# Will this change to a Trainium2 kernel pass its check?

The kernel runs 3 model parts in a row (unet, mamba780, pythia1b) on the 8 cores of one Trainium2 chip. It is written with Tile and Bass and kept as a source tree under src/, which a build step joins into one file. The check builds it, runs it in the instruction-level simulator with the race detector on, and compares the outputs with a reference. The source before the change passes.

## The change

~~~diff
--- a/src/mamba/conv.py
+++ b/src/mamba/conv.py
@@ -27,13 +27,12 @@
     pe, s = k.pe, k.sb
     pe.wait_ge(k.sem("mc.dv"), 2)
     for j in range(4):
-        for q in range(3):
-            at = LEFT - 3 + j + 128 * q
-            mm = pe.matmul(bank[32 * q : 32 * q + 32, 0:128], s["dpg"][:, j], s["uS"][:, 0, at : at + 128], start=(j == 0), stop=(j == 3), tile_position=(0, 32 * q))
+        at = LEFT - 3 + j
+        mm = pe.matmul(bank[0:32, 0:384], s["dpg"][:, j], s["uS"][:, 0, at : at + 384], start=(j == 0), stop=(j == 3), tile_position=(0, 0))
     mm.then_inc(k.sem("mc.pe"), 1)
 def share_send(k, bank):
     s, a, v, ac, dv = k.sb, k.act, k.dve, k.sem("mc.ac"), k.sem("mc.dv")
-    x, e, m = bank[0:96, 0:128], s["pga"][:], s["pgm"][:]
+    x, e, m = bank[0:32, 0:384], s["pga"][:], s["pgm"][:]
     a.wait_ge(k.sem("mc.pe"), 1)
     a.activation(e, x, ACT.Abs).then_inc(ac, 1)
     a.wait_ge(ac, 1)
@@ -48,5 +47,5 @@
     v.tensor_tensor(s["pgs"][:], x, m, ALU.mult).then_inc(dv, 1)
     k.pool.wait_ge(dv, 4)
     for b, name in enumerate(("putT", "getT")):
-        to_all(k, s[name][:], s["pgs"][b : 6 * SHARE : 2, :], "R (j c) t -> S (R c) (j t)", k.sem("mq.in"), k.sem("mg.l"), j=3)
+        to_all(k, s[name][:], s["pgs"][b : 2 * SHARE : 2, :], "R c t -> S (R c) t", k.sem("mq.in"), k.sem("mg.l"))
 
--- a/src/mamba/plan.py
+++ b/src/mamba/plan.py
@@ -19,17 +19,19 @@
 PLAN += pack("UA", 19456, [("wcol", (P, 10), BF), ("pick", (P, 112), BF)])
 PLAN += pack("UA", 2560, [("xrow", (LAST, CH), BF), ("xres", (P, 12, LAST), BF)])
 PLAN += pack("MA", 0, [("sq", (P, CHUNKS, 384), BF)])
+PLAN += pack("MA", 0, [("pga", (32, 384), F32), ("pgm", (32, 384), F32)])
 PLAN += pack("MA", 0, [("sz", (P, 3, MINE), BF), ("mg", (P, 3, MINE), BF), ("gT", (P, 3, 384), BF), ("sqj", (P, MINE), BF)])
 PLAN += pack("MA", 7680, [("Rb", (P, 384), F32), ("uS", (P, 4, 392), BF), ("valT", (P, 3, 384), BF), ("putT", (P, 384), BF), ("getT", (P, 384), BF)])
 PLAN += pack("MA", 16992, [
-    ("dg", (P, 12, 128), BF), ("dpg", (P, 4, 32), BF), ("pga", (96, 128), F32), ("pgm", (96, 128), F32), ("pgs", (96, 128), BF), ("dskip", (P, 3, 128), BF),
+    ("dg", (P, 12, 128), BF), ("dpg", (P, 4, 32), BF), ("dskip", (P, 3, 128), BF),
     ("mvrow", (17, 128), BF), ("trow", (4, 512), BF), ("tpg", (4, 2 * SHARE), BF), ("brow3", (1, 18), BF), ("gcol", (P, 17), F32), ("tapc", (P, 16), F32), ("b18", (P, 18), F32), ("skc", (P, 3), F32), ("rst", (P, 3), F32),
     ("dx", (P, 18), F32), ("dl", (P, 18), F32), ("dt", (P, 18), F32), ("da", (P, 18), F32), ("na", (P, 6), F32), ("nrl", (P, 18), F32),
     ("tot", (P, 18), F32), ("er", (P, 18), F32), ("de", (P, 18), F32), ("et", (P, 18), F32), ("ssq", (P, 3), F32),
     ("rs", (96, 3), F32), ("rs24", (24, 1), F32), ("pickx", (P, 112), F32),
     ("f2", (P, 12), F32), ("f3", (P, 6), F32)])
 PLAN += pack("UG", 12288, [("pb2", (P, CH), BF)])
-PLAN += pack("MA", 16992, [("rxs", (96, 3, 512), BF), ("vald3", (P, MINE), BF)])
+PLAN += pack("MA", 16992, [("rxs", (96, 3, 512), BF)])
+PLAN += pack("MW", 23552, [("vald3", (P, MINE), BF), ("pgs", (32, 384), BF)])
 FIRST = UNET_LOADS
 L_U, L_UX, L_KP, L_Z, L_ZX, L_O = range(FIRST, FIRST + 6)
 LOADS = FIRST + 6
~~~

## Review

The change moves pga, pgm, pgs and vald3 to other offsets and reshapes the share matmul to one 32-row bank span. What does src/mamba/plan.py place in each region, and at which offsets?

~~~text
$ cat -n src/mamba/plan.py | sed -n '1,80p'
1	from concourse import bass
2	from src.common.arena import pack
3	from src.common.kernel import BF, F32, P
4	from src.mamba.config import CH, CHUNKS, EXTRA, HEADS, INNER, LAST, MINE, ROWS, SHARE, STATE
5	from src.unet.plan import LOADS as UNET_LOADS
6	KC = CHUNKS + EXTRA
7	PLAN = pack("CONST", 4096, [("tri", (P, 128), F32), ("ones_f", (P, 128), F32), ("mask4", (P, 512), BF), ("mask_f", (P, 512), F32)])
8	PLAN += pack("MW", 0, [("wu", (P, KC, MINE), BF), ("wz", (P, KC, MINE), BF), ("wpg", (P, KC, 2 * SHARE), BF), ("wpi", (P, CHUNKS, 2 * SHARE), BF), ("wdt", (P, KC, HEADS), BF)])
9	PLAN += pack("CONST", 1632, [("tri_bf", (P, 128), BF), ("dah", (P, 18), BF), ("dal", (P, 18), BF), ("gT24", (P, 3, 32), BF)])
10	PLAN += pack("MO", 0, [("wor", (P, 3, CH), BF)])
11	PLAN += pack("UG", 0, [("rx", (ROWS, 3, CH), BF), ("r24", (96, 2, CH), BF), ("link", (P, 384), BF), ("put2", (P, 2, 128), BF), ("pb", (P, 2, CH), BF),
12	                       ("ssg24", (LAST, 8), F32), ("ssr", (96, 8, 3), F32)])
13	PLAN += pack("UG", 9216, [("yb", (P, 3, 512), BF)])
14	PLAN += pack("UG", 15360, [("p24", (96, 512), BF)])
15	PLAN += pack("MA", 7680, [("rb", (P, 3, CH), BF)])
16	PLAN += pack("UA", 6400, [
17	    ("E", (P, 18, 128), BF), ("vald", (P, 3, MINE), BF), ("vald2", (P, 2, MINE), BF), ("S1", (P, MINE), BF), ("S2", (P, MINE), BF),
18	    ("ysum", (P, 2, MINE), F32)])
19	PLAN += pack("UA", 19456, [("wcol", (P, 10), BF), ("pick", (P, 112), BF)])
20	PLAN += pack("UA", 2560, [("xrow", (LAST, CH), BF), ("xres", (P, 12, LAST), BF)])
21	PLAN += pack("MA", 0, [("sq", (P, CHUNKS, 384), BF)])
22	PLAN += pack("MA", 0, [("sz", (P, 3, MINE), BF), ("mg", (P, 3, MINE), BF), ("gT", (P, 3, 384), BF), ("sqj", (P, MINE), BF)])
23	PLAN += pack("MA", 7680, [("Rb", (P, 384), F32), ("uS", (P, 4, 392), BF), ("valT", (P, 3, 384), BF), ("putT", (P, 384), BF), ("getT", (P, 384), BF)])
24	PLAN += pack("MA", 16992, [
25	    ("dg", (P, 12, 128), BF), ("dpg", (P, 4, 32), BF), ("pga", (96, 128), F32), ("pgm", (96, 128), F32), ("pgs", (96, 128), BF), ("dskip", (P, 3, 128), BF),
26	    ("mvrow", (17, 128), BF), ("trow", (4, 512), BF), ("tpg", (4, 2 * SHARE), BF), ("brow3", (1, 18), BF), ("gcol", (P, 17), F32), ("tapc", (P, 16), F32), ("b18", (P, 18), F32), ("skc", (P, 3), F32), ("rst", (P, 3), F32),
27	    ("dx", (P, 18), F32), ("dl", (P, 18), F32), ("dt", (P, 18), F32), ("da", (P, 18), F32), ("na", (P, 6), F32), ("nrl", (P, 18), F32),
28	    ("tot", (P, 18), F32), ("er", (P, 18), F32), ("de", (P, 18), F32), ("et", (P, 18), F32), ("ssq", (P, 3), F32),
29	    ("rs", (96, 3), F32), ("rs24", (24, 1), F32), ("pickx", (P, 112), F32),
30	    ("f2", (P, 12), F32), ("f3", (P, 6), F32)])
31	PLAN += pack("UG", 12288, [("pb2", (P, CH), BF)])
32	PLAN += pack("MA", 16992, [("rxs", (96, 3, 512), BF), ("vald3", (P, MINE), BF)])
33	FIRST = UNET_LOADS
34	L_U, L_UX, L_KP, L_Z, L_ZX, L_O = range(FIRST, FIRST + 6)
35	LOADS = FIRST + 6
36	def _rows(dst, src):
37	    by = src.rearrange("(r q) n -> r q n", q=160)
38	    return [(dst[:, 0:8], src.rearrange("(r q) n -> q r n", q=160)[0:128])] + [(dst[:, 8 + h], by[:, 128 + h : 160 : 2]) for h in range(2)]
39	def _extra(dst, src):
40	    last = src[1408:1440].rearrange("(c h) n -> c h n", h=2)
41	    return [(dst[:, 10], src[1280:1408]), (dst[0:96, 11], src[1440:1536]), (dst[0:16, 12:14], last)]
42	def loads(k):
43	    mine = k.ins["mamba780_w_u"][:, bass.ds(k.rank(k.sp) * MINE, MINE)]
44	    return [[_rows(dst, src[0:1280]), _extra(dst, src)] for dst, src in ((k.sb["wu"], mine), (k.sb["wz"], k.ins["mamba780_w_z"]))]
45	def shared(k, eng, x):
46	    return [x[:, bass.ds(k.rank(eng) * SHARE + at, SHARE)] for at in (INNER, INNER + STATE)]
47	def shared_loads(k):
48	    out = []
49	    for b, src in enumerate(shared(k, k.pool, k.ins["mamba780_w_u"])):
50	        dst = k.sb["wpg"][:, :, SHARE * b : SHARE * b + SHARE]
51	        out += _rows(dst, src[0:1280]) + _extra(dst, src)
52	    return out
53	def dt_loads(k):
54	    dst, src = k.sb["wdt"], k.ins["mamba780_w_dt"]
55	    return _rows(dst, src[0:1280]) + _extra(dst, src)
56	def output_loads(k):
57	    by = k.ins["mamba780_w_o"].rearrange("(m p) n -> p m n", p=128)
58	    return [[(k.sb["wor"][:, m], by[:, m]) for m in range(3)]]
59	def vectors(k):
60	    s, ins = k.sb, {x: k.ins[f"mamba780_{x}"] for x in ("g_a", "taps", "dt_bias", "a_log", "skip", "g_o")}
61	    g, r = ins["g_a"], s["mvrow"]
62	    by = g[0:1280].rearrange("(r q) -> r q", q=160)
63	    out = [(r[0:8, :], by[:, 0:128], False)]
64	    out += [(r[8 + h : 9 + h, :].rearrange("o (r c) -> o r c", r=8), by[:, 128 + h : 160 : 2].unsqueeze(0), True) for h in range(2)]
65	    out += [(r[10:11, :], g[1280:1408].unsqueeze(0), False), (r[11:12, 0:96], g[1440:1536].unsqueeze(0), False)]
66	    out += [(r[12 + h : 13 + h, 0:16], g[1408 + h : 1440 : 2].unsqueeze(0), True) for h in range(2)]
67	    out += [(r[14:17, :], ins["g_o"].rearrange("(m p) -> m p", p=128), False)]
68	    mine = ins["taps"][:, bass.ds(k.rank(k.act) * MINE, MINE)]
69	    out += [(s["trow"][:, 0:384], mine, False)] + [(s["tpg"][:, SHARE * b : SHARE * b + SHARE], x, False) for b, x in enumerate(shared(k, k.act, ins["taps"]))]
70	    return out + [(s["brow3"][:, 6 * i : 6 * i + 6], ins[x].unsqueeze(0), False) for i, x in enumerate(("dt_bias", "a_log", "skip"))]
~~~

The change edits the share functions in src/mamba/conv.py. Which waits and increments surround share and share_send, and what does each function read and write?

~~~text
$ cat -n src/mamba/conv.py | sed -n '1,60p'
1	from src.common.exchange import to_all
2	from src.common.kernel import ACT, ALU
3	from src.mamba.config import SHARE
4	LEFT = 8
5	BANK = (1, 3, 4, 5)
6	READY = (4, 5, 6, 7)
7	def pad(k):
8	    k.dve.memset(k.sb["gT24"][:], 0.0)
9	    k.dve.memset(k.sb["uS"][:, :, 0:LEFT], 0.0).then_inc(k.sem("mc.dv"), 1)
10	def scale(k, x):
11	    v = k.dve
12	    v.wait_ge(k.sem("mn.dv"), 2)
13	    v.wait_ge(k.sem("mj.pe"), READY[x])
14	    v.tensor_tensor(k.sb["uS"][:, x, LEFT : LEFT + 384], k.ps[BANK[x]][:, 0:384], k.sb["Rb"][:], ALU.mult).then_inc(k.sem("mc.dv"), 1)
15	def taps(k, x):
16	    pe, s = k.pe, k.sb
17	    pe.wait_ge(k.sem("mc.dv"), 4 + x)
18	    for j in range(4):
19	        at = LEFT - 3 + j
20	        mm = pe.matmul(k.ps[BANK[x]][:, 0:384], s["dg"][:, 4 * (x - 1) + j], s["uS"][:, x, at : at + 384], start=(j == 0), stop=(j == 3))
21	    mm.then_inc(k.sem("mc.pe"), 1)
22	def activate(k, x):
23	    a, s = k.act, k.sb
24	    a.wait_ge(k.sem("mc.pe"), 1 + x)
25	    a.activation(s["valT"][:, x - 1], k.ps[BANK[x]][:, 0:384], ACT.Silu).then_inc(k.sem("mc.ac"), 1)
26	def share(k, bank):
27	    pe, s = k.pe, k.sb
28	    pe.wait_ge(k.sem("mc.dv"), 2)
29	    for j in range(4):
30	        for q in range(3):
31	            at = LEFT - 3 + j + 128 * q
32	            mm = pe.matmul(bank[32 * q : 32 * q + 32, 0:128], s["dpg"][:, j], s["uS"][:, 0, at : at + 128], start=(j == 0), stop=(j == 3), tile_position=(0, 32 * q))
33	    mm.then_inc(k.sem("mc.pe"), 1)
34	def share_send(k, bank):
35	    s, a, v, ac, dv = k.sb, k.act, k.dve, k.sem("mc.ac"), k.sem("mc.dv")
36	    x, e, m = bank[0:96, 0:128], s["pga"][:], s["pgm"][:]
37	    a.wait_ge(k.sem("mc.pe"), 1)
38	    a.activation(e, x, ACT.Abs).then_inc(ac, 1)
39	    a.wait_ge(ac, 1)
40	    a.activation(e, e, ACT.Exp, scale=-1.0).then_inc(ac, 1)
41	    a.wait_ge(ac, 2)
42	    a.activation(e, e, ACT.Ln, bias=1.0).then_inc(ac, 1)
43	    v.wait_ge(ac, 3)
44	    v.scalar_tensor_tensor(m, x, 0.0, e, ALU.min, ALU.subtract).then_inc(dv, 1)
45	    a.wait_ge(dv, 3)
46	    a.activation(m, m, ACT.Exp).then_inc(ac, 1)
47	    v.wait_ge(ac, 4)
48	    v.tensor_tensor(s["pgs"][:], x, m, ALU.mult).then_inc(dv, 1)
49	    k.pool.wait_ge(dv, 4)
50	    for b, name in enumerate(("putT", "getT")):
51	        to_all(k, s[name][:], s["pgs"][b : 6 * SHARE : 2, :], "R (j c) t -> S (R c) (j t)", k.sem("mq.in"), k.sem("mg.l"), j=3)
~~~

In plan.py pga and pgm now start region MA at 0, beside sq, sz, mg, gT and sqj, while pgs and vald3 go to region MW at 23552, beside the weights; conv.py shows mc.pe, mc.ac and mc.dv guarding the chain. Which lines of src/ touch these tiles?

~~~text
$ grep -rnE '"(sq|sz|mg|gT|sqj|pga|pgm|pgs|vald3|rxs|wpg|wpi|wdt|wu|wz|putT|getT)"' src
src/mamba/proj.py:6:    y, w = k.sb["yT"], k.sb["wu"]
src/mamba/proj.py:11:    y, w = k.sb["yT"], k.sb["wdt"]
src/mamba/proj.py:21:        mm = k.pe.matmul(bank[32 * g : 32 * g + 32, 0:384], k.sb["wpi"][:, ch], k.sb["yT"][:, ch],
src/mamba/proj.py:25:    whole(k, bank[:, 0:384], lambda ch: k.sb["wu"][:, ch, at : at + 128], lambda ch: k.sb["yT"][:, ch], k.sem("mj.pe"))
src/mamba/proj.py:27:    y, w = k.sb["yT"], k.sb["wz"]
src/mamba/norm.py:7:    y, sq = k.sb["yT"], k.sb["sq"]
src/mamba/norm.py:21:            mm = pe.matmul(bank[:, i : i + 1], s["sq"][:, ch, 128 * i : 128 * i + 128], s["wcol"][:, ch : ch + 1], start=(ch == 0), stop=(ch == 9))
src/mamba/rows.py:22:    k.act.copy(s["rxs"][:, i], bank[0:96, :]).then_inc(k.sem("mr.rx"), 1)
src/mamba/rows.py:44:        mm = pe.matmul(bank[:], s["gT"][:, m, 128 * i : 128 * i + 128], s["wor"][:, m, 512 * n : 512 * n + 512], start=(m == 0), stop=(m == 2))
src/mamba/rows.py:67:    v.scalar_tensor_tensor(s["yb"][0:96, i], bank[0:96, :], s["rs"][:, i : i + 1], s["rxs"][:, i], ALU.mult, ALU.add).then_inc(k.sem("mr.y"), 1)
src/mamba/gate.py:7:    k.act.activation(k.sb["sz"][:, c], bank[:, 0:MINE], ACT.Silu, scale=k.sb["rst"][:, c : c + 1]).then_inc(k.sem("mg.ac"), 1)
src/mamba/gate.py:18:    v.tensor_tensor(s["mg"][:, c], y, s["sz"][:, c], ALU.mult).then_inc(k.sem("mg.out"), 1)
src/mamba/gate.py:22:    a.activation(s["sqj"][:], s["mg"][:, c], ACT.Square, accum_out=s["ssq"][:, c : c + 1]).then_inc(k.sem("mg.sq"), 1)
src/mamba/gate.py:27:    turn_blocks(k, zip(columns(b, 3), columns(s["mg"][:, c], 3))).then_inc(k.sem("mg.pe"), 1)
src/mamba/gate.py:33:    v.tensor_tensor(s["gT"][:, :, 128 * c : 128 * c + 128], src, gain.to_broadcast([128, 3, 128]), ALU.mult).then_inc(k.sem("mg.t"), 1)
src/mamba/plan.py:8:PLAN += pack("MW", 0, [("wu", (P, KC, MINE), BF), ("wz", (P, KC, MINE), BF), ("wpg", (P, KC, 2 * SHARE), BF), ("wpi", (P, CHUNKS, 2 * SHARE), BF), ("wdt", (P, KC, HEADS), BF)])
src/mamba/plan.py:21:PLAN += pack("MA", 0, [("sq", (P, CHUNKS, 384), BF)])
src/mamba/plan.py:22:PLAN += pack("MA", 0, [("sz", (P, 3, MINE), BF), ("mg", (P, 3, MINE), BF), ("gT", (P, 3, 384), BF), ("sqj", (P, MINE), BF)])
src/mamba/plan.py:23:PLAN += pack("MA", 7680, [("Rb", (P, 384), F32), ("uS", (P, 4, 392), BF), ("valT", (P, 3, 384), BF), ("putT", (P, 384), BF), ("getT", (P, 384), BF)])
src/mamba/plan.py:25:    ("dg", (P, 12, 128), BF), ("dpg", (P, 4, 32), BF), ("pga", (96, 128), F32), ("pgm", (96, 128), F32), ("pgs", (96, 128), BF), ("dskip", (P, 3, 128), BF),
src/mamba/plan.py:32:PLAN += pack("MA", 16992, [("rxs", (96, 3, 512), BF), ("vald3", (P, MINE), BF)])
src/mamba/plan.py:44:    return [[_rows(dst, src[0:1280]), _extra(dst, src)] for dst, src in ((k.sb["wu"], mine), (k.sb["wz"], k.ins["mamba780_w_z"]))]
src/mamba/plan.py:50:        dst = k.sb["wpg"][:, :, SHARE * b : SHARE * b + SHARE]
src/mamba/plan.py:54:    dst, src = k.sb["wdt"], k.ins["mamba780_w_dt"]
src/mamba/conv.py:36:    x, e, m = bank[0:96, 0:128], s["pga"][:], s["pgm"][:]
src/mamba/conv.py:48:    v.tensor_tensor(s["pgs"][:], x, m, ALU.mult).then_inc(dv, 1)
src/mamba/conv.py:50:    for b, name in enumerate(("putT", "getT")):
src/mamba/conv.py:51:        to_all(k, s[name][:], s["pgs"][b : 6 * SHARE : 2, :], "R (j c) t -> S (R c) (j t)", k.sem("mq.in"), k.sem("mg.l"), j=3)
src/mamba/ssd.py:15:        mm = pe.matmul(bank[:, t], s["putT"][:, t], s["getT"][:, t])
src/mamba/ssd.py:36:        mm = pe.transpose(b5[:, 512 + 128 * c : 640 + 128 * c], s["putT"][:, 128 * c : 128 * c + 128], eye[:])
src/mamba/ssd.py:46:    v.tensor_tensor(heads(s["vald3"][:]), turned(k, 0), over(s["f3"], 0, HEAD), ALU.mult).then_inc(dv, 1)
src/mamba/ssd.py:59:    terms = ((0, s["vald3"][:]), (1, s["vald2"][:, 1])) if n == 2 else ((0, s["vald2"][:, 0]),)
src/mamba/ssd.py:77:    k.pe.matmul(bank[:, 0:MINE], k.sb["getT"][:, 128 * c : 128 * c + 128], k.sb[f"S{c}"][:]).then_inc(k.sem("ms.pe"), 1)
src/mamba/prep.py:77:    scaled(k, k.dve, "wu", range(10))
src/mamba/prep.py:78:    scaled(k, k.act, "wz", range(10))
src/mamba/prep.py:80:    repeated(k, k.sb["wu"], k.sb["wu"])
src/mamba/prep.py:83:    turned = s["wpg"][:].rearrange("p k (b c) -> p k c b", b=2)
src/mamba/prep.py:84:    pairs = s["wpi"][:].rearrange("p k (c b) -> p k c b", b=2)
src/mamba/prep.py:87:    for at, w, src, g in ((15, s["wdt"], s["wdt"], gain.to_broadcast([128, 10, 6])), (20, pairs, turned, gain4)):
src/mamba/prep.py:92:    repeated(k, k.sb["wz"], k.sb["wz"])
~~~

The pack calls use the regions MA, MW, UA, UG, MO and CONST. Which other plans pack into MA or MW?

~~~text
$ grep -rnE '"(MA|MW|UA|UG|MO)"|^MINE|^SHARE|^CH|^EXTRA|^HEADS|^LAST|^INNER|^STATE|^ROWS' src
src/mamba/config.py:2:HEADS, HEAD = 6, 64
src/mamba/config.py:3:MINE = HEADS * HEAD
src/mamba/config.py:4:LAST = 24
src/mamba/config.py:5:ROWS = 16
src/mamba/config.py:6:CHUNKS = 10
src/mamba/config.py:7:EXTRA = 4
src/mamba/config.py:9:SHARE = STATE // 8
src/mamba/plan.py:8:PLAN += pack("MW", 0, [("wu", (P, KC, MINE), BF), ("wz", (P, KC, MINE), BF), ("wpg", (P, KC, 2 * SHARE), BF), ("wpi", (P, CHUNKS, 2 * SHARE), BF), ("wdt", (P, KC, HEADS), BF)])
src/mamba/plan.py:10:PLAN += pack("MO", 0, [("wor", (P, 3, CH), BF)])
src/mamba/plan.py:11:PLAN += pack("UG", 0, [("rx", (ROWS, 3, CH), BF), ("r24", (96, 2, CH), BF), ("link", (P, 384), BF), ("put2", (P, 2, 128), BF), ("pb", (P, 2, CH), BF),
src/mamba/plan.py:13:PLAN += pack("UG", 9216, [("yb", (P, 3, 512), BF)])
src/mamba/plan.py:14:PLAN += pack("UG", 15360, [("p24", (96, 512), BF)])
src/mamba/plan.py:15:PLAN += pack("MA", 7680, [("rb", (P, 3, CH), BF)])
src/mamba/plan.py:16:PLAN += pack("UA", 6400, [
src/mamba/plan.py:19:PLAN += pack("UA", 19456, [("wcol", (P, 10), BF), ("pick", (P, 112), BF)])
src/mamba/plan.py:20:PLAN += pack("UA", 2560, [("xrow", (LAST, CH), BF), ("xres", (P, 12, LAST), BF)])
src/mamba/plan.py:21:PLAN += pack("MA", 0, [("sq", (P, CHUNKS, 384), BF)])
src/mamba/plan.py:22:PLAN += pack("MA", 0, [("sz", (P, 3, MINE), BF), ("mg", (P, 3, MINE), BF), ("gT", (P, 3, 384), BF), ("sqj", (P, MINE), BF)])
src/mamba/plan.py:23:PLAN += pack("MA", 7680, [("Rb", (P, 384), F32), ("uS", (P, 4, 392), BF), ("valT", (P, 3, 384), BF), ("putT", (P, 384), BF), ("getT", (P, 384), BF)])
src/mamba/plan.py:24:PLAN += pack("MA", 16992, [
src/mamba/plan.py:31:PLAN += pack("UG", 12288, [("pb2", (P, CH), BF)])
src/mamba/plan.py:32:PLAN += pack("MA", 16992, [("rxs", (96, 3, 512), BF), ("vald3", (P, MINE), BF)])
src/mamba/ssd.py:5:STATE_DV, STATE_PE, COPIED_DV = {2: 5, 1: 7}, {2: 4, 1: 7}, {2: 9, 1: 12}
src/pythia/config.py:2:CHUNKS = CH // 128
src/pythia/config.py:13:ROWS = (("g_a", 16), ("b_a", 16), ("g_m", 16), ("b_m", 16), ("b_q", 2), ("b_k", 2), ("b_up", 8), ("b_o", 2), ("b_down", 2), ("b_v", 2))
src/pythia/plan.py:7:PLAN += pack("MA", 0, [("kp", (P, TOK, HEAD), BF)])
src/pythia/plan.py:9:PLAN += [("wdown", (P, UP, 2048), BF, "MW", 0), ("pwo", (P, 2, 2048), BF, "MW", 32768)]
src/pythia/plan.py:11:PLAN += pack("UA", 1280, [("y2row", (TOK, 2048), BF)])
src/pythia/plan.py:12:PLAN += pack("UA", 6400, [
src/pythia/plan.py:18:PLAN += pack("MA", 0, [("rv", (P, 8, 2 * TOK), F32), ("po", (P, CHUNKS, TOK), F32), ("ysl", (P, 2, TOK), F32),
src/unet/config.py:2:MINE = CH // 8
src/unet/config.py:3:CHUNKS = 10
src/unet/plan.py:7:    ("groups_f", (P, 512), F32, "UA", 14944),
src/unet/plan.py:16:    ("gA", (P, CHUNKS, POS), BF, "UG", 0),
src/unet/plan.py:17:    ("gB", (P, CHUNKS, POS), BF, "UG", 10240),
src/unet/plan.py:18:    ("xt", (P, 4, MINE), BF, "UA", 0),
src/unet/plan.py:19:    ("x0", (P, 512), BF, "UA", 1280),
src/unet/plan.py:20:    ("x1", (P, 128), BF, "UA", 2304),
src/unet/plan.py:21:    ("xn0", (P, 512), F32, "UA", 2560),
src/unet/plan.py:22:    ("xn1", (P, 128), F32, "UA", 4608),
(67 lines in all)
~~~

In MW, vald3 lies at 23552 to 24320 and pgs at 24320 to 25088; kp and rv of src/pythia/plan.py start MA at 0 and wdown starts MW at 0. What are their sizes and load numbers?

~~~text
$ cat -n src/pythia/plan.py | sed -n '1,70p'
1	from src.common.arena import pack
2	from src.common.kernel import BF, F32, P
3	from src.mamba.plan import L_KP, LOADS as MAMBA_LOADS
4	from src.pythia.config import CHUNKS, HEAD, NROWS, OWN, TOK, UP
5	PLAN = pack("PK", 0, [("kT", (P, 2, TOK, 128), BF), ("pwq", (P, CHUNKS, HEAD), BF), ("pwk", (P, CHUNKS, HEAD), BF), ("pwv", (P, CHUNKS, HEAD), BF),
6	                      ("vp", (P, TOK, HEAD), BF)])
7	PLAN += pack("MA", 0, [("kp", (P, TOK, HEAD), BF)])
8	PLAN += pack("UW", 0, [("wup", (P, CHUNKS, 128 * UP), BF)])
9	PLAN += [("wdown", (P, UP, 2048), BF, "MW", 0), ("pwo", (P, 2, 2048), BF, "MW", 32768)]
10	PLAN += pack("SPARE", 3584, [("prow", (NROWS, 128), BF), ("pcol", (P, NROWS), F32), ("rot", (64, 64), BF)])
11	PLAN += pack("UA", 1280, [("y2row", (TOK, 2048), BF)])
12	PLAN += pack("UA", 6400, [
13	    ("xT", (P, CHUNKS, TOK), BF), ("ha", (P, CHUNKS, TOK), BF), ("hm", (P, CHUNKS, TOK), BF), ("pgain", (P, 4, CHUNKS, TOK), BF), ("pt1", (P, CHUNKS, TOK), BF),
14	    ("xf", (P, OWN, TOK), F32), ("xsq", (P, OWN, TOK), BF), ("xh", (P, OWN, TOK), BF), ("rsb", (P, TOK), F32), ("lnm", (P, TOK), F32), ("lnr", (P, TOK), F32),
15	    ("dgs", (TOK, TOK), F32), ("qk", (P, 2, 2, TOK), BF), ("vT", (P, 2, TOK), F32), ("prod", (P, 2, TOK), F32), ("sS", (P, TOK), F32),
16	    ("pe1", (TOK, 130), BF), ("pT", (P, TOK), BF), ("dg2", (TOK, 2, TOK), F32), ("rp", (P, 2, TOK), F32), ("mixT", (P, 2, TOK), BF),
17	    ("upb", (P, UP, TOK), F32), ("hid", (P, UP, TOK), BF), ("eye8", (P, 128), BF)])
18	PLAN += pack("MA", 0, [("rv", (P, 8, 2 * TOK), F32), ("po", (P, CHUNKS, TOK), F32), ("ysl", (P, 2, TOK), F32),
19	                          ("y2s", (TOK, HEAD), BF), ("smx", (TOK, 4), F32)])
20	L_VP, L_UP0, L_UP1, L_PO, L_DN0, L_DN1 = range(MAMBA_LOADS, MAMBA_LOADS + 6)
21	def _thirds(dst, src, cuts):
22	    return [(dst[:, a:b], src[:, a:b]) for a, b in zip(cuts, cuts[1:])]
23	def _rows(x):
24	    return x.rearrange("(k p) n -> p k n", p=128)
25	def early(k):
26	    past = k.ins["pythia1b_k_past"].rearrange("b o s e -> s (b o) e")
27	    return [_thirds(k.sb["kp"], past, (0, 8, 16, 24))]
28	def attention(k, names):
29	    return [(k.sb[f"pw{x}"][:], _rows(k.ins[f"pythia1b_w_{x}"])) for x in names]
30	def values(k):
31	    return [_thirds(k.sb["vp"], k.ins["pythia1b_v_past"].rearrange("b o s e -> s (b o) e"), (0, 8, 16, 24))]
32	def up(k, half):
33	    cuts = (0, 3, 6, 8) if half == 0 else (8, 11, 14, 16)
34	    return [_thirds(k.sb["wup"], _rows(k.ins["pythia1b_w_up"]), cuts)]
35	def down(k, half):
36	    cuts = (0, 2, 3, 4) if half == 0 else (4, 6, 7, 8)
37	    return [_thirds(k.sb["wdown"], _rows(k.ins["pythia1b_w_down"]), cuts)]
38	def out(k):
39	    o, w = _rows(k.ins["pythia1b_w_o"]), k.sb["pwo"]
40	    return [[(w[:, 0], o[:, 0]), (w[:, 1, 0:1024], o[:, 1, 0:1024]), (w[:, 1, 1024:2048], o[:, 1, 1024:2048])]]
~~~

The plan of src/mamba names a load L_KP. Where are the loads, with the names wdown, kp and pwo, issued?

~~~text
$ grep -rnE 'wdown|"kp"|L_KP|L_U\b|L_UX|L_Z|L_ZX|L_O\b|"MW"|shared_loads|dt_loads|L_DOWN|pwo' src
src/mamba/output.py:7:from src.mamba.plan import L_O
src/mamba/output.py:29:    pe.wait_ge(*loaded(k, L_O))
src/mamba/plan.py:8:PLAN += pack("MW", 0, [("wu", (P, KC, MINE), BF), ("wz", (P, KC, MINE), BF), ("wpg", (P, KC, 2 * SHARE), BF), ("wpi", (P, CHUNKS, 2 * SHARE), BF), ("wdt", (P, KC, HEADS), BF)])
src/mamba/plan.py:34:L_U, L_UX, L_KP, L_Z, L_ZX, L_O = range(FIRST, FIRST + 6)
src/mamba/plan.py:47:def shared_loads(k):
src/mamba/plan.py:53:def dt_loads(k):
src/mamba/prep.py:6:from src.mamba.plan import L_U, L_UX, L_Z, L_ZX, vectors
src/mamba/prep.py:73:    for eng, loads in ((k.dve, (L_U, L_UX)), (k.act, (L_Z, L_ZX))):
src/pythia/output.py:20:            pe.matmul(bank[:, TOK * o : TOK * o + TOK], s["pwo"][:, m, 128 * o : 128 * o + 128], s["mixT"][:, m], start=False, stop=False, skip_group_check=True)
src/pythia/output.py:26:            mm = pe.matmul(bank[:, TOK * o : TOK * o + TOK], s["wdown"][:, j, 128 * o : 128 * o + 128], s["hid"][:, j], start=False,
src/pythia/plan.py:3:from src.mamba.plan import L_KP, LOADS as MAMBA_LOADS
src/pythia/plan.py:7:PLAN += pack("MA", 0, [("kp", (P, TOK, HEAD), BF)])
src/pythia/plan.py:9:PLAN += [("wdown", (P, UP, 2048), BF, "MW", 0), ("pwo", (P, 2, 2048), BF, "MW", 32768)]
src/pythia/plan.py:27:    return [_thirds(k.sb["kp"], past, (0, 8, 16, 24))]
src/pythia/plan.py:37:    return [_thirds(k.sb["wdown"], _rows(k.ins["pythia1b_w_down"]), cuts)]
src/pythia/plan.py:39:    o, w = _rows(k.ins["pythia1b_w_o"]), k.sb["pwo"]
src/pythia/prep.py:5:from src.pythia.plan import L_KP
src/pythia/prep.py:32:    pe.wait_ge(ring(k, L_KP), TURN * (L_KP // RING + 1))
src/pythia/prep.py:38:            mm = pe.transpose(bank[:, 128 * i : 128 * i + 128], s["kp"][:, b0 + i, 128 * m : 128 * m + 128], s["eye_bf"][:])
src/schedule.py:45:    stream.issue(k, mamba.L_U, first + pythia.early(k) + later + mamba.output_loads(k))
src/schedule.py:47:    stream.issue_by(k.pool, k.sem("w.dt"), mamba.dt_loads(k))
src/schedule.py:48:    stream.issue_by(k.pool, k.sem("w.dt"), mamba.shared_loads(k))
~~~

The grep showed src/mamba/norm.py as writer and reader of sq, which shares MA 0 with the new pga. What ends the life of sq?

~~~text
$ cat -n src/mamba/norm.py | sed -n '1,60p'
1	from src.common.exchange import arrival
2	from src.common.kernel import ACT, ALU
3	from src.mamba.config import CH, CHUNKS, EPS
4	GATHER = 4
5	SPLIT = (("mn.sqd", range(0, 7)), ("mn.sqa", range(7, 10)))
6	def squares(k):
7	    y, sq = k.sb["yT"], k.sb["sq"]
8	    for eng in (k.dve, k.act):
9	        for piece, value in (("A", 48), ("F", 96), ("B", 48)):
10	            eng.wait_ge(arrival(k, GATHER, piece), value)
11	    for ch in SPLIT[0][1]:
12	        k.dve.tensor_tensor(sq[:, ch], y[:, ch], y[:, ch], ALU.mult).then_inc(k.sem("mn.sqd"), 1)
13	    for ch in SPLIT[1][1]:
14	        k.act.activation(sq[:, ch], y[:, ch], ACT.Square).then_inc(k.sem("mn.sqa"), 1)
15	def sums(k, bank):
16	    s, pe, v, tp, dv = k.sb, k.pe, k.dve, k.sem("mn.pe"), k.sem("mn.dv")
17	    for name, chunks in SPLIT:
18	        pe.wait_ge(k.sem(name), len(chunks))
19	    for i in range(3):
20	        for ch in range(CHUNKS):
21	            mm = pe.matmul(bank[:, i : i + 1], s["sq"][:, ch, 128 * i : 128 * i + 128], s["wcol"][:, ch : ch + 1], start=(ch == 0), stop=(ch == 9))
22	    mm.then_inc(tp, 1)
23	    v.wait_ge(tp, 1)
24	    v.tensor_scalar(s["rst"][:], bank[:, 0:3], 1.0 / CH, EPS, ALU.mult, ALU.add).then_inc(dv, 1)
25	    a, ac, rst = k.act, k.sem("mn.ac"), s["rst"][:]
26	    a.wait_ge(dv, 1)
27	    a.activation(rst, rst, ACT.Ln).then_inc(ac, 1)
28	    a.wait_ge(ac, 1)
29	    a.activation(rst, rst, ACT.Exp, scale=-0.5).then_inc(ac, 1)
30	def spread(k, bank):
31	    s, pe, tp = k.sb, k.pe, k.sem("mn.pe")
32	    pe.wait_ge(k.sem("mn.ac"), 2)
33	    for i in range(3):
34	        mm = pe.matmul(bank[:, 128 * i : 128 * i + 128], s["rst"][:, i : i + 1].to_broadcast([128, 128]), s["eye"][:])
35	    mm.then_inc(tp, 1)
36	    k.dve.wait_ge(tp, 2)
37	    k.dve.tensor_copy(s["Rb"][:], bank[:, 0:384]).then_inc(k.sem("mn.dv"), 1)
~~~

kp is MA 0, wdown is MW 0 with half 0 and half 1 as separate loads, and the grep showed src/schedule.py issuing loads from line 45 on. Which steps follow, and which waits precede later loads into MA and MW?

~~~text
$ cat -n src/schedule.py | sed -n '81,160p'
81	    decay.cumulate(k, b[0])
82	    m_conv.share(k, b[2])
83	    m_conv.share_send(k, b[2])
84	    decay.fades(k, 0, b[7], "mn.dv", 1)
85	    decay.fades(k, 1, b[0], "md.dv", 8)
86	    decay.fades(k, 2, b[6], "mn.dv", 2)
87	    for x in (1, 2):
88	        m_conv.scale(k, x)
89	    decay.fades(k, 3, b[7], "mf.ac", 4)
90	    decay.fades(k, 4, b[0], "mf.ac", 8)
91	    decay.factors(k)
92	    load_table(k, SILU)
93	    k.pe.wait_ge(k.sem("un.y"), 4)
94	    proj.channels(k, b[5], 256)
95	    m_conv.scale(k, 3)
96	    rows.residual(k)
97	    output.send_rows(k, y0)
98	    stream.issue_by(k.pool, k.sem("w.qkv"), pythia.attention(k, "kv"))
99	    rows.repeat(k)
100	    for x in (1, 2, 3):
101	        m_conv.taps(k, x)
102	        m_conv.activate(k, x)
103	    k.pe.wait_ge(k.sem("mf.ac"), 16)
104	    ssd.link(k, b[7])
105	    ssd.turn(k)
106	    ssd.values(k)
107	    proj.gate(k, b[6], 2, "mf.ac", 12)
108	    gate.silu(k, 2, b[6])
109	    ssd.late_values(k, 1)
110	    ssd.state(k, 2, b[0])
111	    ssd.state_copy(k, 2, b[0])
112	    ssd.inside(k, 2, b[1])
113	    ssd.late_values(k, 0)
114	    ssd.carried_pe(k, 2, b[2])
115	    ssd.carried_dve(k, 2, b[2])
116	    ssd.state(k, 1, b[3])
117	    ssd.inside(k, 1, b[5])
118	    ssd.inside(k, 0, b[4])
119	    gate.gate(k, 2, b[1])
120	    ssd.state_copy(k, 1, b[3])
121	    rows.spread(k, 0, b[2], (k.sem("ms.dv"), 11))
122	    gate.turn(k, 2, b[6])
123	    m_output.partial24(k, b[7])
124	    ssd.carried_pe(k, 1, b[0])
125	    k.pe.wait_ge(k.sem("mg.dv"), 1)
126	    k.pe.wait_ge(k.sem("mr.rx"), 1)
127	    m_output.residual_rows(k, b[1], b[2])
128	    proj.gate(k, b[3], 1, "ms.dv", 12)
129	    gate.silu(k, 1, b[3])
130	    ssd.carried_dve(k, 1, b[0])
131	    gate.gate(k, 1, b[5])
132	    m_output.residual_turn(k, b[2])
133	    proj.gate(k, b[6], 0, "mg.t", 2)
134	    gate.silu(k, 0, b[6])
135	    gate.turn(k, 1, b[3])
136	    gate.gate(k, 0, b[4])
137	    rows.spread(k, 1, b[7], (k.sem("mo.p24"), 1))
138	    rows.spread(k, 2, b[1], (k.sem("mo.x"), 3))
139	    rows.partial_pe(k, 0, b[0], (k.sem("ms.dv"), 13))
140	    rows.copy(k, 0, b[0])
141	    gate.turn(k, 0, b[6])
142	    load_table(k, SQRT)
143	    rows.squares_send(k)
144	    rows.partial_pe(k, 1, b[7], (k.sem("mr.rx"), 2))
145	    rows.copy(k, 1, b[7])
146	    p_prep.gains(k)
147	def pythia_layer(k, y1):
148	    b = k.ps
149	    k.sp.wait_ge(k.sem("mj.pe"), 10)
150	    k.sp.wait_ge(k.sem("mg.r24"), 64)
151	    stream.issue(k, pythia.L_PO, pythia.out(k) + pythia.down(k, 0) + pythia.down(k, 1))
152	    k.pe.wait_ge(k.sem("mg.t"), 4)
153	    m_output.sum24(k, b[6])
154	    rows.partial_pe(k, 2, b[2], (k.sem("mo.x"), 4))
155	    rows.copy(k, 2, b[2])
156	    rows.partial_pe(k, 3, b[5], (k.sem("mg.dv"), 2))
157	    rows.copy(k, 3, b[5])
158	    rows.partial_send(k, 0)
159	    p_norm.mean(k, b[6][:, 312:336])
160	    rows.partial_pe(k, 4, b[1], (k.sem("mr.rx"), 3))
~~~

The new share_send calls to_all, imported from src/common/exchange.py, without j and with a shorter pattern. How does it rearrange source and destination?

~~~text
$ cat -n src/common/exchange.py | sed -n '1,60p'
1	from concourse.replica_groups import get_cc_xor_peer_info
2	from src.common.kernel import CORES
3	PIECES = 64
4	def to_all(k, dst, src, pattern, arrived, local, **sizes):
5	    return k.pool.remote_dma_broadcast_einops(dst, src, remote_sem=arrived, local_sem=local, repeat=pattern, sizes=sizes or None)
6	def deal(k, dst, src, pattern, arrived, local):
7	    return k.pool.remote_dma_broadcast_einops(dst, src, remote_sem=arrived, local_sem=local, rearrange=pattern)
8	def arrival(k, n, piece):
9	    return k.sem(f"ag{n % 2}{piece}")
10	def sent(k, n):
11	    return k.sem(f"agl{n % 2}"), PIECES * (n // 2 + 1)
12	def gather160(k, n, buf, wide, fold, cut, sem, value):
13	    width = wide.shape[1]
14	    js = width // 128
15	    local = k.sem(f"agl{n % 2}")
16	    def straight(piece, a, b):
17	        to_all(k, buf[:, 0:8, a:b], wide[:, a:b], "R p t -> S p R t", arrival(k, n, piece), local)
18	    k.pool.wait_ge(sem, value - 1)
19	    straight("A", 0, cut)
20	    k.pool.wait_ge(sem, value)
21	    for h in range(2):
22	        to_all(k, buf[:, 8 + h, 0:width], fold[h : 32 * js : 2, :], "R (j c) t -> S (R c) (j t)", arrival(k, n, "F"), local, j=js)
23	    straight("B", cut, width)
24	def engines(rank):
25	    mask = get_cc_xor_peer_info(rank, rank).peer_dma_mask
26	    return [e for e in range(16) if mask >> e & 1]
27	GAIN = sum(len(engines(r)) for r in range(1, CORES))
28	def to_rank0(k, moves, sem):
29	    for arm in k.pool.switch_core_id(n=128):
30	        r = arm.logical % CORES
31	        if r == 0:
32	            k.pool.nop()
33	            continue
34	        peer = get_cc_xor_peer_info(arm.logical, r)
35	        assert peer.peer_dma_mask == sum(1 << e for e in engines(r))
36	        todo = moves(r)
37	        for i, (dst, src) in enumerate(todo):
38	            mask = sum(1 << e for e in engines(r)[i :: len(todo)])
39	            k.pool.remote_dma(dst, src, k.sem(sem), k.sem("p2p"), peer.peer_pid, peer.peer_routing_id, mask)
40	def on_rank0_wait(k, sem, value, ready):
41	    for arm in k.pool.switch_core_id(n=128):
42	        if arm.logical % CORES == 0:
43	            k.pool.wait_ge(k.sem(sem), value)
44	        else:
45	            k.pool.nop()
46	    k.pool.nop().then_inc(k.sem(ready), 1)
47	def sends_done(k, calls):
48	    for arm in k.pool.switch_core_id(n=128):
49	        r = arm.logical % CORES
50	        if r:
51	            k.pool.wait_ge(k.sem("p2p"), calls * len(engines(r)))
52	        else:
53	            k.pool.nop()
~~~

The DN1 load of MW bytes 16384 to 32768 waits at schedule.py 149 and 150 for mj.pe 10 and mg.r24 64, on SP alone, and covers the new vald3 and pgs; the call to_all takes the pattern as is. When does src/mamba/ssd.py write and read vald3 and bank 2?

~~~text
$ cat -n src/mamba/ssd.py | sed -n '1,80p'
1	from src.common.kernel import ALU, BF
2	from src.mamba.config import HEAD, HEADS, MINE
3	INSIDE, CARRIED_PE, CARRIED_DV = {2: 5, 1: 8, 0: 9}, {2: 6, 1: 10}, {2: 11, 1: 13}
4	FIRST_DV = {2: 6, 1: 8, 0: 10}
5	STATE_DV, STATE_PE, COPIED_DV = {2: 5, 1: 7}, {2: 4, 1: 7}, {2: 9, 1: 12}
6	def heads(ap):
7	    return ap.rearrange("p (h e) -> p h e", h=HEADS)
8	def over(col, c, n):
9	    return col[:, HEADS * c : HEADS * c + HEADS].unsqueeze(2).to_broadcast([128, HEADS, n])
10	def link(k, bank):
11	    s, pe, a, v = k.sb, k.pe, k.act, k.dve
12	    pe.wait_ge(k.sem("mq.in"), 32)
13	    for c in range(3):
14	        t = slice(128 * c, 128 * c + 128)
15	        mm = pe.matmul(bank[:, t], s["putT"][:, t], s["getT"][:, t])
16	    mm.then_inc(k.sem("ms.pe"), 1)
17	    a.wait_ge(k.sem("ms.pe"), 1)
18	    a.copy(s["link"][:], bank[:, 0:384]).then_inc(k.sem("ms.ac"), 1)
19	    v.wait_ge(k.sem("ms.ac"), 1)
20	    v.wait_ge(k.sem("mf.ac"), 18)
21	    for c in (2, 1, 0):
22	        e = s["E"][:, 6 * c : 6 * c + 6]
23	        v.tensor_tensor(e, e, s["link"][:, 128 * c : 128 * c + 128].unsqueeze(1).to_broadcast([128, HEADS, 128]), ALU.mult).then_inc(k.sem("ms.dv"), 1)
24	def turn(k):
25	    s, pe, sp = k.sb, k.pe, k.sem("ms.pe")
26	    b4, b5, eye = k.ps[4][:].bitcast(BF), k.ps[5][:].bitcast(BF), s["eye_bf"]
27	    pe.wait_ge(k.sem("mc.ac"), 7)
28	    pe.wait_ge(k.sem("mq.in"), 32)
29	    for c in range(3):
30	        for m in range(3):
31	            dst = (b4[:, 512 * c : 512 * c + 384] if c < 2 else b5[:, 0:384])[:, 128 * m : 128 * m + 128]
32	            mm = pe.transpose(dst, s["valT"][:, m, 128 * c : 128 * c + 128], eye[:])
33	        if c == 1:
34	            mm.then_inc(sp, 1)
35	    for c in range(2):
36	        mm = pe.transpose(b5[:, 512 + 128 * c : 640 + 128 * c], s["putT"][:, 128 * c : 128 * c + 128], eye[:])
37	    mm.then_inc(sp, 1)
38	def turned(k, c):
39	    b4, b5 = k.ps[4][:].bitcast(BF), k.ps[5][:].bitcast(BF)
40	    return heads(b4[:, 512 * c : 512 * c + 384] if c < 2 else b5[:, 0:384])
41	def values(k):
42	    s, v, a, sp, dv = k.sb, k.dve, k.act, k.sem("ms.pe"), k.sem("ms.dv")
43	    a.wait_ge(sp, 3)
44	    a.copy(s["put2"][:].rearrange("p c n -> p (c n)"), k.ps[5][:].bitcast(BF)[:, 512:768]).then_inc(k.sem("ms.ac"), 1)
45	    v.wait_ge(sp, 2)
46	    v.tensor_tensor(heads(s["vald3"][:]), turned(k, 0), over(s["f3"], 0, HEAD), ALU.mult).then_inc(dv, 1)
47	    v.tensor_tensor(heads(s["vald2"][:, 1]), turned(k, 1), over(s["f2"], 1, HEAD), ALU.mult).then_inc(dv, 1)
48	    v.wait_ge(k.sem("ms.ac"), 2)
49	    v.tensor_tensor(heads(s["vald"][:, 2]), turned(k, 2), over(s["dt"], 2, HEAD), ALU.mult).then_inc(dv, 1)
50	def late_values(k, c):
51	    s, v, dv = k.sb, k.dve, k.sem("ms.dv")
52	    if c == 1:
53	        v.tensor_tensor(heads(s["vald2"][:, 0]), turned(k, 0), over(s["f2"], 0, HEAD), ALU.mult).then_inc(dv, 1)
54	    v.tensor_tensor(heads(s["vald"][:, c]), turned(k, c), over(s["dt"], c, HEAD), ALU.mult).then_inc(dv, 1)
55	def state(k, n, bank):
56	    s, pe = k.sb, k.pe
57	    pe.wait_ge(k.sem("ms.dv"), STATE_DV[n])
58	    pe.wait_ge(k.sem("ms.ac"), 2)
59	    terms = ((0, s["vald3"][:]), (1, s["vald2"][:, 1])) if n == 2 else ((0, s["vald2"][:, 0]),)
60	    for c, val in terms:
61	        mm = pe.matmul(bank[:, 0:MINE], s["put2"][:, c], val, start=(c == 0), stop=(c == n - 1))
62	    mm.then_inc(k.sem("ms.pe"), 1)
63	def state_copy(k, n, bank):
64	    k.dve.wait_ge(k.sem("ms.pe"), STATE_PE[n])
65	    k.dve.tensor_copy(k.sb[f"S{n}"][:], bank[:, 0:MINE]).then_inc(k.sem("ms.dv"), 1)
66	def inside(k, c, bank):
67	    s, pe = k.sb, k.pe
68	    pe.wait_ge(k.sem("ms.dv"), FIRST_DV[c])
69	    for m in range(3):
70	        pe.matmul(bank[:, 128 * m : 128 * m + 128], s["valT"][:, m, 128 * c : 128 * c + 128], s["dskip"][:, m], start=(m == 0), stop=False, skip_group_check=True)
71	    for h in range(HEADS):
72	        mm = pe.matmul(bank[:, HEAD * h : HEAD * h + HEAD], s["E"][:, 6 * c + h], s["vald"][:, c, HEAD * h : HEAD * h + HEAD],
73	                       start=False, stop=(h == HEADS - 1), skip_group_check=True)
74	    mm.then_inc(k.sem("ms.pe"), 1)
75	def carried_pe(k, c, bank):
76	    k.pe.wait_ge(k.sem("ms.dv"), COPIED_DV[c])
77	    k.pe.matmul(bank[:, 0:MINE], k.sb["getT"][:, 128 * c : 128 * c + 128], k.sb[f"S{c}"][:]).then_inc(k.sem("ms.pe"), 1)
78	def carried_dve(k, c, bank):
79	    k.dve.wait_ge(k.sem("ms.pe"), CARRIED_PE[c])
80	    k.dve.tensor_tensor(heads(k.sb["ysum"][:, c - 1]), heads(bank[:, 0:MINE]), over(k.sb["er"], c, HEAD), ALU.mult).then_inc(k.sem("ms.dv"), 1)
~~~

Hazards open: DN1 against the reads of vald3, DN1 against the asynchronous read of pgs, sz and mg against pga and pgm, bank 2, and the broadcast shape. Which sends increment mg.r24, and after which PE and DVE work?

~~~text
$ cat -n src/mamba/output.py | sed -n '1,70p'
1	from src.common.exchange import to_all
2	from src.common.kernel import ALU, AXIS, BF
3	from src.common.roots import by_act
4	from src.common.stream import loaded
5	from src.common.turn import columns, turn
6	from src.mamba.config import EPS, INNER, LAST
7	from src.mamba.plan import L_O
8	def residual_rows(k, bank_a, bank_b):
9	    s, a = k.sb, k.act
10	    wide, fold, x = bank_a[:].bitcast(BF), bank_b[:].bitcast(BF), s["xrow"]
11	    rows = columns(wide[0:LAST], 8) + columns(fold[0:LAST], 2)
12	    turn(k, [(dst, s["yT"][:, ch, 384 - LAST : 384]) for ch, dst in enumerate(rows)]).then_inc(k.sem("mo.xp"), 1)
13	    by = x[:, 0:1280].rearrange("p (r q) -> p r q", q=160)
14	    a.wait_ge(k.sem("mo.xp"), 1)
15	    a.copy(by[:, :, 0:128], wide[0:LAST, 0:1024].rearrange("p (r q) -> p r q", q=128))
16	    for h in range(2):
17	        a.copy(by[:, :, 128 + h : 160 : 2], fold[0:LAST, 128 * h : 128 * h + 128].rearrange("p (r c) -> p r c", r=8)).then_inc(k.sem("mo.x"), 1)
18	    a.wait_ge(k.sem("mo.x"), 2)
19	    a.copy(x[:, 1280:1536], x[:, 0:256]).then_inc(k.sem("mo.x"), 1)
20	def residual_turn(k, bank):
21	    s, pe, a, x = k.sb, k.pe, k.act, k.sb["xrow"]
22	    turned = bank[:].bitcast(BF)[:, 0 : 12 * LAST]
23	    pe.wait_ge(k.sem("mo.x"), 3)
24	    turn(k, zip(columns(turned, 12, LAST), columns(x[:], 12))).then_inc(k.sem("mo.xp"), 1)
25	    a.wait_ge(k.sem("mo.xp"), 2)
26	    a.copy(s["xres"][:].rearrange("p c t -> p (c t)"), turned).then_inc(k.sem("mo.x"), 1)
27	def partial24(k, bank):
28	    s, pe, a, p = k.sb, k.pe, k.act, k.pool
29	    pe.wait_ge(*loaded(k, L_O))
30	    pe.wait_ge(k.sem("mg.t"), 1)
31	    for m in range(3):
32	        for n in range(3):
33	            mm = pe.matmul(bank[32 * n : 32 * n + 32, :], s["gT24"][:, m], s["wor"][:, m, 512 * n : 512 * n + 512], start=(m == 0), stop=(m == 2),
34	                           tile_position=(0, 32 * n))
35	    mm.then_inc(k.sem("mo.pe24"), 1)
36	    a.wait_ge(k.sem("mo.pe24"), 1)
37	    a.copy(s["p24"][:], bank[0:96, :]).then_inc(k.sem("mo.p24"), 1)
38	    here, sent = k.sem("mg.r24"), k.sem("mg.l")
39	    p.wait_ge(k.sem("mg.sq"), 1)
40	    to_all(k, s["ssg24"][:].unsqueeze(2), s["ssq"][128 - LAST : 128, 2:3], "R p i -> S p R i", here, sent)
41	    p.wait_ge(k.sem("mo.p24"), 1)
42	    for n in range(3):
43	        to_all(k, s["r24"][:, :, 512 * n : 512 * n + 512], s["p24"][32 * n : 32 * n + LAST, :], "R (h a) c -> S (R a) h c", here, sent, h=2)
44	def sum24(k, bank):
45	    s, pe, v, dv = k.sb, k.pe, k.dve, k.sem("mo.dv24")
46	    bank_s = bank[:, 12 * LAST : 13 * LAST]
47	    pe.wait_ge(k.sem("mg.r24"), 64)
48	    for ch in range(12):
49	        for h in range(2):
50	            mm = pe.matmul(bank[:, LAST * ch : LAST * ch + LAST], s["r24"][:, h, 128 * ch : 128 * ch + 128], s["pick"][0:96, 32 + 24 * h : 56 + 24 * h],
51	                           start=(h == 0), stop=(h == 1))
52	    mm.then_inc(k.sem("mo.pe24"), 1)
53	    v.wait_ge(k.sem("mg.r24"), 64)
54	    v.tensor_reduce(s["rs24"][:], s["ssg24"][:], AXIS.X, ALU.add).then_inc(dv, 1)
55	    v.wait_ge(dv, 1)
56	    v.tensor_scalar(s["dgs"][:], s["eye"][0:LAST, 0:LAST], s["rs24"][:], None, ALU.mult).then_inc(dv, 1)
57	    pe.wait_ge(dv, 2)
58	    pe.matmul(bank_s, s["ones_f"][0:LAST, :], s["dgs"][:]).then_inc(k.sem("mo.pe24"), 1)
59	    v.wait_ge(k.sem("mo.pe24"), 3)
60	    v.tensor_scalar(s["rsb"][:], bank_s, 1.0 / INNER, EPS, ALU.mult, ALU.add).then_inc(dv, 1)
61	    by_act(k, s["rsb"][:], dv, 3, k.sem("mo.rs"), 1)
62	    v.wait_ge(dv, 4)
63	    y = bank[:, 0 : 12 * LAST].rearrange("p (c t) -> p c t", t=LAST)
64	    v.tensor_tensor(s["xf"][:], y, s["rsb"][:].unsqueeze(1).to_broadcast([128, 12, LAST]), ALU.mult).then_inc(dv, 1)
65	    v.wait_ge(dv, 5)
66	    v.wait_ge(k.sem("mo.x"), 4)
67	    v.tensor_tensor(s["xT"][:, 0:12], s["xf"][:], s["xres"][:], ALU.add).then_inc(dv, 1)
~~~

The grep showed wpi, wdt and wz read in src/mamba/proj.py, and SP waits for mj.pe 10. Which matmuls increment mj.pe, and which one is the tenth?

~~~text
$ cat -n src/mamba/proj.py | sed -n '1,40p'
1	from src.common.exchange import arrival
2	from src.common.project import pieces, whole
3	from src.mamba.config import CHUNKS, MINE
4	from src.mamba.norm import GATHER
5	def first(k, bank, aside):
6	    y, w = k.sb["yT"], k.sb["wu"]
7	    k.pe.wait_ge(k.sem("mp.w"), 14)
8	    pieces(k, GATHER, 48, 256, 384, [
9	        (bank, lambda ch, at=at: w[:, ch, at : at + 128], lambda ch, a, b: y[:, ch, a:b], k.sem("mj.pe")) for at in (0,)], (1, aside))
10	def dt(k, bank):
11	    y, w = k.sb["yT"], k.sb["wdt"]
12	    for piece, value in (("F", 96), ("B", 48)):
13	        k.pe.wait_ge(arrival(k, GATHER, piece), value)
14	    k.pe.wait_ge(k.sem("mp.w"), 19)
15	    for i in range(3):
16	        whole(k, bank[:, 6 * i : 6 * i + 6], lambda ch: y[:, ch, 128 * i : 128 * i + 128], lambda ch: w[:, ch], k.sem("mj.pe"))
17	def group(k, bank):
18	    k.pe.wait_ge(k.sem("mp.w"), 24)
19	    for ch in range(CHUNKS):
20	        g = ch % 4
21	        mm = k.pe.matmul(bank[32 * g : 32 * g + 32, 0:384], k.sb["wpi"][:, ch], k.sb["yT"][:, ch],
22	                         start=(ch < 4), stop=(ch > 5), tile_position=(0, 32 * g))
23	    mm.then_inc(k.sem("mj.pe"), 1)
24	def channels(k, bank, at):
25	    whole(k, bank[:, 0:384], lambda ch: k.sb["wu"][:, ch, at : at + 128], lambda ch: k.sb["yT"][:, ch], k.sem("mj.pe"))
26	def gate(k, bank, i, sem, value):
27	    y, w = k.sb["yT"], k.sb["wz"]
28	    k.pe.wait_ge(k.sem(sem), value)
29	    k.pe.wait_ge(k.sem("mp.w"), 28)
30	    whole(k, bank[:, 0:MINE], lambda ch: y[:, ch, 128 * i : 128 * i + 128], lambda ch: w[:, ch], k.sem("mj.pe"))
~~~

That the detector credits the chain of arrivals as the end of the read of pgs stays open. What does the check report for the changed kernel?

## Verdict

1. The change makes share write bank 2 as 32 x 384 and moves pga and pgm to MA 0 and 1536, vald3 to MW 23552 and pgs to MW 24320. Before, no later load touched pgs or vald3; now DN1 (wdown bytes 16384 to 32768) overwrites both.
2. pga, pgm after sq: ACT waits mc.pe 1, DVE waits mc.ac 3; conv.py 12 put mn.dv 2, hence the sums on PE, ahead. sz and mg (bytes 0 to 4608) come later: activate waits on taps, whose mc.dv 5 follows the last pgm read at mc.dv 4 on DVE.
3. vald3: state(2) reads it on PE before proj.gate 0, whose increment makes mj.pe 10; SP waits for that (schedule.py 149).
4. Weightiest: the asynchronous broadcast of pgs. SP waits mg.r24 64, four calls of 16, likely 2 per sender each. Each sender issues its p24 after mo.p24, behind partial24 on PE, behind mq.in 32, so every core has received pgs. That the detector credits this chain was not read in its code; likely it does.
5. Data: row 2c+b with 384 columns gives the same 128 x 384 result as the old (j c) form. uS ends at column 392. Counts of mc.pe, mc.dv and mq.in are unchanged. The send's encoding limits were not read; likely fine.
6. Bank 2's next writer, carried_pe, waits ms.dv 9 after the DVE reads. Outcome: passes.

Forecast: passes.

## The check

~~~text
tile_stack_unet_mamba780_pythia1b.py: 39 modules, 1947 lines
Relative error of output 0 in the simulator: 2.766e-03
Relative error of output 1 in the simulator: 4.561e-03
Relative error of output 2 in the simulator: 5.539e-03
1 passed
~~~

## What the pass rests on

The changed kernel passed, and the mg.r24 wait on SP at schedule.py 150 stands between the broadcast of pgs and the loads from L_PO on. pwo also reaches past MW, as it ends at 32768 plus 8192. Do the plans place other tiles in SPARE that those loads would overwrite?

~~~text
$ grep -rnE '"SPARE"|"YT"' src
src/pythia/plan.py:10:PLAN += pack("SPARE", 3584, [("prow", (NROWS, 128), BF), ("pcol", (P, NROWS), F32), ("rot", (64, 64), BF)])
src/unet/plan.py:55:    ("yT", (P, CHUNKS, 384), BF, "YT", 0),
~~~

The grep showed yT in YT and prow, pcol and rot from SPARE 3584 on as the list for these two regions, so pwo overwrites just yT there, read on PE. What happens if SP no longer waits for mg.r24 before it issues the loads?

The wait for mg.r24 64 on SP (schedule.py 150) orders DN1, which overwrites MW 16384 to 32768, after the broadcasts that read pgs at MW 24320. Each sender's p24 follows its own wait for mq.in 32, so 64 shows that all cores hold this core's pgs. Without it, mj.pe 10 shows that this core received from the others, and nothing shows that its own sends were read out. The race detector should report a RaceCondition between the wdown load of half 1 and the remote DMA's read of pgs.

~~~diff
--- a/src/schedule.py
+++ b/src/schedule.py
@@ -147,7 +147,6 @@
 def pythia_layer(k, y1):
     b = k.ps
     k.sp.wait_ge(k.sem("mj.pe"), 10)
-    k.sp.wait_ge(k.sem("mg.r24"), 64)
     stream.issue(k, pythia.L_PO, pythia.out(k) + pythia.down(k, 0) + pythia.down(k, 1))
     k.pe.wait_ge(k.sem("mg.t"), 4)
     m_output.sum24(k, b[6])
~~~

Data race: a RaceCondition in the simulator between the DMA write of wdown (src/pythia/plan.py, down, half 1) and the broadcast from conv.py that reads pgs, likely on several workers.

~~~text
tile_stack_unet_mamba780_pythia1b.py: 39 modules, 1946 lines
E   concourse.bass_interp.WorkerRaceCondition: Worker process crashed during simulation: 1 (exit code 1), 2 (exit code 1), 3 (exit code 1), 4 (exit code 1), 5 (exit code 1), 6 (exit code 1), 7 (exit code 1), 8 (exit code 1)
E   Worker 1 raised bass_rust.RaceCondition: Single-core race (core 0)
E   WRITE(timed_kernel/wdown_230) without proper synchronization with prior op READ(timed_kernel/pgs_222) that updates mg_l to 16, but this WRITE only waited on mg_l >= 0. The prior op reads the source of core 0's remote-DMA group 20: 3 of 8 directions arrived; core 0 semaphore 176: arrival value 2, this WRITE is ordered after 32; core 3 semaphore 176: arrival value 6, this WRITE is ordered after 0; core 6 semaphore 176: arrival value 8, this WRITE is ordered after 0 (semaphore values counted in increments since the start of the program). The current op is SDMA packets on HWDGE queue of SP (qSPDynamicHW) engines 0,1,2,3,4,5,6,7,8,9,10,11,12,13,14,15 (#63 on engine 0).
E   Prior Instruction I-1915 :  PL RemoteDMABroadcastHostgenTriggerAnt wait:S[unet_pe]>=1 out=[dt.bfloat16@timed_kernel/putT_189_set:[[384, 128], [1, 384]]] in=[dt.bfloat16@timed_kernel/pgs_222_set:[[768, 16], [1, 384]]] contiguous_bytes=768 remote_sem=176 remote_sem_name=mq_in local_sem_update=SyncUpdate(sync_type='semaphore', id=177, ant_name='mg_l', update_mode='sem-add-imm', update_value=16, update_reg=None) src_stride_d=0 src_stride_i=524288 src_stride_j=0 dst_stride_s=4194304 dst_stride_i=262144 dst_stride_j=0 dim_i=16 dim_j=1 dst_shared=False cce=0 cce_dtype=0 replica_group_size=8 port_peer_only=False  layer=timed_kernel
E   Current Instruction I-2572 :  SP DMACopy wait:S[w4]>=96 out=[dt.bfloat16@timed_kernel/wdown_230_set+8192:[[16384, 128], [2048, 2], [1, 2048]]] in=[dt.bfloat16@pythia1b_w_down_set+1048576:[[2048, 128], [262144, 2], [1, 2048]]] queue=qSPDynamicHW mode=Copy oob_is_err=True cce_op=AluOpType.bypass single_packet=False ant_dge_precooked=True  update:S[w4]+=16 layer=timed_kernel
E   Prior READ AP: PhysicalAccessPattern(ap=[[768, 16], [1, 384]], offset=0, dtype=dt.bfloat16, dynamic_ap_info=None, memref='timed_kernel/pgs_222', memsetref='timed_kernel/pgs_222_set', shape_register=None, bass_ap=None)
E   Current WRITE AP: PhysicalAccessPattern(ap=[[16384, 128], [2048, 2], [1, 2048]], offset=8192, dtype=dt.bfloat16, dynamic_ap_info=None, memref='timed_kernel/wdown_230', memsetref='timed_kernel/wdown_230_set', shape_register=None, bass_ap=None)
E   Shadow view of prior READ:1501
E   Shadow view of current WRITE:1861
E   Prior Instruction Traceback:
E     File "test_sim_stack_unet_mamba780_pythia1b.py", line 1161, in test_tile_stack_unet_mamba780_pythia1b
E       _rtest()
E     File "test_sim_stack_unet_mamba780_pythia1b.py", line 867, in test_tile_stack_unet_mamba780_pythia1b
E       _ret = tile_stack_unet_mamba780_pythia1b_kernel(tc, ins, outs)
E     File "src/main.py:9, in tile_stack_unet_mamba780_pythia1b_kernel
E       schedule__run(common_kernel__Kernel(tc, ins, outs))
E     File "src/schedule.py:225, in schedule__run
E       schedule__mamba_layer(k, y0)
E     File "src/schedule.py:83, in schedule__mamba_layer
E       mamba_conv__share_send(k, b[2])
E     File "src/mamba/conv.py:50, in mamba_conv__share_send
E       common_exchange__to_all(k, s[name][:], s["pgs"][b : 2 * mamba_config__SHARE : 2, :], "R c t -> S (R c) t", k.sem("mq.in"), k.sem("mg.l"))
E     File "src/common/exchange.py:5, in common_exchange__to_all
E       return k.pool.remote_dma_broadcast_einops(dst, src, remote_sem=arrived, local_sem=local, repeat=pattern, sizes=sizes or None)
E     File "concourse/bass.py", line 830, in remote_dma_broadcast_einops
E   Current Instruction Traceback:
E     File "test_sim_stack_unet_mamba780_pythia1b.py", line 1161, in test_tile_stack_unet_mamba780_pythia1b
E       _rtest()
E     File "test_sim_stack_unet_mamba780_pythia1b.py", line 867, in test_tile_stack_unet_mamba780_pythia1b
E       _ret = tile_stack_unet_mamba780_pythia1b_kernel(tc, ins, outs)
E     File "src/main.py:9, in tile_stack_unet_mamba780_pythia1b_kernel
E       schedule__run(common_kernel__Kernel(tc, ins, outs))
E     File "src/schedule.py:226, in schedule__run
E       schedule__pythia_layer(k, y1)
E     File "src/schedule.py:150, in schedule__pythia_layer
E       common_stream__issue(k, pythia_plan__L_PO, pythia_plan__out(k) + pythia_plan__down(k, 0) + pythia_plan__down(k, 1))
E     File "src/common/stream.py:13, in common_stream__issue
E       k.sp.dma_start(out=dst, in_=src).then_inc(common_stream__ring(k, i), 16)
E   caused by RuntimeError: in instruction I-2572: OpDebugInfo(OpDebugInfoData { op_name: None, tensorizer_id: None, filename: Some("tile_stack_unet_mamba780_pythia1b.py"), lineno: Some(188), bass_funcname: Some("common_stream__issue"), kernel_name: Some("test_tile_stack_unet_mamba780_pythia1b:timed_kernel"), 
E   (The other workers' errors are in this exception's `raised`, and on stderr.)
1 failed
~~~

## Why

The change places pgs at byte 24320 of MW in src/mamba/plan.py, where half 1 of wdown later lands. In src/schedule.py, SP waits for mg.r24 to reach 64 before issuing that load. A core's p24 sends follow its PE's wait for mq.in 32, so their arrivals carry back that the pgs broadcasts had landed there. The changed kernel passed; with just the mg.r24 wait removed, worker 1's RaceCondition named the wdown write against the remote DMA's read of pgs, the write being ordered after 0 of mq_in on cores 3 and 6. The runs do not isolate the mj.pe 10 wait for vald3, or the order around pga and pgm in MA.

In these runs, the wdown load over pgs held with SP's mg.r24 wait and raced without it; before the change pgs lay in MA, outside wdown.

Read before the verdict: src/mamba/plan.py:1-80, src/mamba/conv.py:1-60, src/pythia/plan.py:1-70, src/mamba/norm.py:1-60, src/schedule.py:81-160, src/common/exchange.py:1-60, src/mamba/ssd.py:1-80, src/mamba/output.py:1-70, src/mamba/proj.py:1-40.
